# Will this change to a Trainium2 kernel pass its check?

The kernel runs 3 model parts in a row (loftr, wavlm, wan) on the 8 cores of one Trainium2 chip. It is written with Tile and Bass and kept as a source tree under src/, which a build step joins into one file. The check builds it, runs it in the instruction-level simulator with the race detector on, and compares the outputs with a reference. The source before the change passes.

## The change

~~~diff
--- a/src/schedule.py
+++ b/src/schedule.py
@@ -149,12 +149,15 @@
     x.scatter(*((flat(n[f"n_parts{c}"]), flat(n[f"n_part{c}"])) for c in range(4)))
     wan.finish(h, k, n)
     yall = [n[f"n_yall{b}"] for b in range(2)]
-    x.direct([y[:, :, :] for y in yall], lambda rank: [(y[:, rank, :], n[f"n_ynat{b}"][:, :]) for b, y in enumerate(yall)],
-             lambda rank: [0], "root")
+    def rows_of(rank):
+        top = rank // 4 * 64
+        return [(y[top : top + 64, rank % 4, :], n[f"n_ynat{b}"][:, :]) for b, y in enumerate(yall)]
+    x.direct([y[:, :, :] for y in yall], rows_of, lambda rank: [0], "root")
     x.settle_all()
     for b, y in enumerate(yall):
-        dst = outs[2][:, b * 768 : b * 768 + 768].rearrange("(r p) f -> p r f", p=NA)
-        (nc.sync, nc.scalar)[b].dma_start(out=dst, in_=y[:, :, :])
+        for group, queue in enumerate((nc.sync, nc.scalar)):
+            dst = outs[2][group * 256 : group * 256 + 256, b * 768 : b * 768 + 768].rearrange("(r p) f -> p r f", p=NA)
+            queue.dma_start(out=dst, in_=y[group * 64 : group * 64 + 64, :, :])
 def run(tc, ins, outs):
     p = Program(tc, ins, outs)
     loftr_layer(p)
--- a/src/wan/plan.py
+++ b/src/wan/plan.py
@@ -73,7 +73,7 @@
     ("n_zero", [128, 768], BF16, "AC", 36864),
     ("n_ynat0", [64, 768], BF16, "AC", 3072),
     ("n_ynat1", [64, 768], BF16, "AC", 4608),
-    ("n_yall0", [64, 8, 768], BF16, "WM", 0),
-    ("n_yall1", [64, 8, 768], BF16, "AC", 6144),
+    ("n_yall0", [128, 4, 768], BF16, "WM", 0),
+    ("n_yall1", [128, 4, 768], BF16, "WM", 6144),
 ]
 
~~~

## Review

The change moves n_yall1 from region AC at 6144 to region WM at 6144 and makes both n_yall tiles 128 partitions by 4 slots. Which files and lines of src/ name n_yall, n_ynat, NA, or the region WM?

~~~text
$ grep -rnE 'n_yall|n_ynat|"WM"|\bNA\b' src
src/wan/layer.py:105:            ins = h.nc.gpsimd.memset(t[f"n_yall{b}"][:, :, :], 0.0)
src/wan/close.py:21:        act.up(nc.scalar.copy(t[f"n_ynat{b}"][:, :], view))
src/wan/close.py:22:        act.holds(t[f"n_ynat{b}"], at=act.n)
src/wan/plan.py:14:    ("n_wckv", [128, 12, 384], BF16, "WM", 18432),
src/wan/plan.py:20:    ("n_kvs2", [128, 2, 2, 192], BF16, "WM", 12288),
src/wan/plan.py:21:    ("n_kv2g", [128, 8, 2, 2, 192], BF16, "WM", 0),
src/wan/plan.py:22:    ("n_k2T", [128, 12, 256], BF16, "WM", 12288),
src/wan/plan.py:40:    ("n_cs", [128, 2, 768], BF16, "WM", 24576),
src/wan/plan.py:49:    ("n_pT", [128, 4, 768], BF16, "WM", 18432),
src/wan/plan.py:71:    ("n_hid", [112, 5, 512], BF16, "WM", 18432),
src/wan/plan.py:74:    ("n_ynat0", [64, 768], BF16, "AC", 3072),
src/wan/plan.py:75:    ("n_ynat1", [64, 768], BF16, "AC", 4608),
src/wan/plan.py:76:    ("n_yall0", [64, 8, 768], BF16, "WM", 0),
src/wan/plan.py:77:    ("n_yall1", [64, 8, 768], BF16, "AC", 6144),
src/schedule.py:10:from src.loftr.config import NA, NB
src/schedule.py:36:        self.y0, self.y1 = Rows(nc, "y0_all", NA + NB, BF16), Rows(nc, "y1_all", NA, BF16)
src/schedule.py:68:    wavlm.project(h, s, k, w, l["l_y"], l["l_y"][:, :, 0:NA])
src/schedule.py:82:    wavlm.close_attention(h, k, w, l["l_y"], l["l_y"][:, :, 0:NA])
src/schedule.py:143:        y0.store(nc.sync, outs[0][0 : 8 * NA, :], 0, NA)
src/schedule.py:144:        y0.store(nc.sync, outs[0][8 * NA :, :], NA, NB)
src/schedule.py:151:    yall = [n[f"n_yall{b}"] for b in range(2)]
src/schedule.py:152:    x.direct([y[:, :, :] for y in yall], lambda rank: [(y[:, rank, :], n[f"n_ynat{b}"][:, :]) for b, y in enumerate(yall)],
src/schedule.py:156:        dst = outs[2][:, b * 768 : b * 768 + 768].rearrange("(r p) f -> p r f", p=NA)
src/loftr/states.py:3:from src.loftr.config import KT, N, NA
src/loftr/states.py:16:    for block, (r0, r1) in enumerate(((0, NA), (NA, N))):
src/loftr/config.py:4:NA, NB = 64, 16
src/loftr/config.py:5:N = NA + NB
src/loftr/project.py:5:from src.loftr.config import B_A, EPS, G_A, KT, N, NA
src/loftr/project.py:66:        for name, cols in (("l_qa", slice(0, NA)), ("l_qb", slice(NA, N))):
src/loftr/plan.py:22:    ("l_qa", [128, 12, 128], BF16, "WM", 0),
src/loftr/plan.py:23:    ("l_qb", [128, 12, 128], BF16, "WM", 3072),
src/loftr/plan.py:30:    ("l_sm", [80, 12, 128], BF16, "WM", 6144),
src/loftr/loads.py:2:from src.loftr.config import N, NA, NB
src/loftr/loads.py:9:        s.load(t["l_xrow"][0:NA, :], x[bass.ds(me * NA, NA), :], t["l_xrow"]),
src/loftr/loads.py:10:        s.load(t["l_xrow"][NA:N, :], x[bass.ds(me * NB + 512, NB), :], t["l_xrow"]),
src/loftr/attend.py:3:from src.loftr.config import KT, N, NA
src/loftr/attend.py:13:            for name, cols in (("l_qa", slice(0, NA)), ("l_qb", slice(NA, N))):
~~~

The grep listed the n_yall lines: plan.py 76 and 77, a memset at src/wan/layer.py line 105, and schedule.py 151; schedule.py 152 and 156 came up for n_ynat and NA. n_ynat0 at 3072 and n_ynat1 at 4608 are 1536 apart, which equals 768 times 2, so offsets are likely bytes. The memset writes both n_yall tiles before peers write into them. Which engine and which waits order that memset, and what comes just before and after it in the layer?

~~~text
$ cat -n src/wan/layer.py | sed -n '60,125p'
60	        h.dve.holds(*_names(t, "kq", "bslot"), k["vecs2"], *h.bank[0:6])
61	def values_rope(h, k, t):
62	    with h.section("wan_rope"):
63	        done = []
64	        for i, slot in enumerate((KA, KB, QA, QB)):
65	            done.append(rope.rotate(
66	                h, k, t, at=qkv.AT[slot], n=qkv.WIDTH[slot], bank=h.bank[Wan.PROJECTED[i]], buffer=i % 2, free=done[i - 2] if i > 1 else 0,
67	                table=512 if slot == QB else 0))
68	        qkv.values(h, t)
69	        h.pe.holds(*_names(t, "ng", "wf", "kq"), k["swap"], *h.bank[0:4], *h.bank[6:8])
70	        h.act.holds(t["n_v"], *h.bank[6:8])
71	        h.dve.holds(*_names(t, "kq", "cs", "t1", "t2", "rot"), *h.bank[0:4])
72	def self_attention(h, k, t):
73	    with h.section("wan_selfatt"):
74	        keys, rq = selfatt.scales(h, k, t)
75	        selfatt.attention(h, k, t, keys, rq)
76	        h.pe.holds(*_names(t, "sg", "rot", "p", "v", "pT"), k["ones"], k["ident"], *h.bank)
77	        h.act.holds(*_names(t, "rk", "rq", "p", "neg", "tot", "pT", "send", "bslot"), *h.bank)
78	        h.dve.holds(*_names(t, "rk", "rq", "rot", "p", "neg", "tot", "pT", "send", "bslot"), k["percore"], *h.bank)
79	def zeros(h, t):
80	    with h.section("wan_zeros"):
81	        h.nc.gpsimd.memset(t["n_zero"][:, :], 0.0)
82	        h.pool.up(h.nc.gpsimd.memset(t["n_q2p"][:, :, 1:3, :], 0.0))
83	        h.pool.holds(t["n_q2p"], t["n_zero"])
84	def token_stages(h, k, t, w):
85	    with h.section("wan_tokens"):
86	        x2b = output.output(h, k, t, w["w_y"][:, :, :])
87	        normed = crosskv.normal_keys(h, k, t)
88	        q = queries.queries(h, k, t, x2b)
89	        keys = crosskv.turn_keys(h, k, t, [h.bank[b] for b in Wan.KEYS_TURNED], normed)
90	        cmix = cross.cross(h, k, t, q, keys)
91	        x3b = cross.cross_output(h, k, t, cmix)
92	        norm.second_norm(h, k, t, x3b)
93	        h.table(GELU)
94	        h.pe.holds(*_names(t, "mixB", "bias", "x2b", "sq", "q2p", "k2T", "p2", "pT2", "kv2g", "cmix", "wco0", "wco1", "wco2", "wco3", "x3b"))
95	        h.pe.holds(k["pick64"], k["ones"], k["ident"], *h.bank)
96	        h.act.holds(*_names(t, "x2", "x2b", "sq", "rs", "p2", "neg", "tot", "pT2", "cmix", "x3", "x3b", "c", "n", "mods", "kv2g", "junk", "r2", "gg", "k2T"), *h.bank)
97	        h.dve.holds(*_names(t, "mixB", "x2", "mods", "q2p", "rs", "neg", "tot", "p2", "pT2", "cmix", "x3", "c", "n", "kv2g", "gg", "r2", "k2T"), w["w_y"], k["vecs2"], *h.bank)
98	def feed_forward(h, k, t):
99	    with h.section("wan_ffn"):
100	        bias = k["vecs2"][:, B_UP : B_UP + 5]
101	        x = _names(t, *(f"hg{c}" for c in range(4)))
102	        have = ffn.up(h, x=x, w=t["n_wup"], bias=bias, hid=t["n_hid"], tiles=UP_TILES, rows=UP_ROWS, banks=h.bank)
103	        h.pool.wait(h.act, have[0])
104	        for b in range(2):
105	            ins = h.nc.gpsimd.memset(t[f"n_yall{b}"][:, :, :], 0.0)
106	        h.pool.up(ins)
107	        h.pool.holds(*_names(t, "yall0", "yall1"))
108	        part = _names(t, *(f"part{c}" for c in range(4)))
109	        ffn.down(h, hid=t["n_hid"], w=t["n_wdown"], part=part, tiles=UP_TILES, rows=UP_ROWS, banks=h.bank, have=have, reuse=UP_TILES)
110	        h.pe.holds(*x, *_names(t, "wup", "wdown", "hid"), *h.bank)
111	        h.act.holds(t["n_hid"], k["vecs2"], *h.bank)
112	        h.dve.holds(*h.bank)
113	def finish(h, k, t):
114	    with h.section("wan_finish"):
115	        close.finish(h, k, t)
116	        h.pe.holds(*_names(t, "parts0", "parts1", "parts2", "parts3", "bias", "y"), k["pick64"], k["ident"], *h.bank[0:4])
117	        h.act.holds(*_names(t, "x2", "y"), *h.bank[0:4])
118	        h.dve.holds(*_names(t, "x2", "x3", "mods"), *h.bank[0:4])
~~~

Below WM byte 12288, src/wan/plan.py lists n_kv2g (line 21, 8*2*2*192*2 = 12288 bytes), which the two n_yall tiles now share; layer.py line 103 makes gpsimd wait for have[0] before the memset. What does src/schedule.py run from the wan feed-forward to the final store?

~~~text
$ cat -n src/schedule.py | sed -n '88,166p'
88	        wan_loads.mod_columns(h, s, n, ins, 1)
89	    wavlm.feed_forward(h, k, w)
90	    x.scatter(*((flat(w[f"w_parts{c}"]), flat(w[f"w_part{c}"])) for c in range(2)))
91	    wan.rope_tables(h, k, n)
92	    wan.fold(h, n, range(3, 6))
93	    wan.keep_warm(h, k, 8)
94	    with s.block(h, "stream_cq3", gate=w["w_parts1"]):
95	        wan_loads.square(s, n, ins, "cq", range(3, 4))
96	    wavlm.finish(h, k, w)
97	def wan_self_attention(p):
98	    h, s, x, k, l, w, n, ins = p.parts()
99	    wan.input_norm(h, k, n, w)
100	    x.gather((flat(n["n_ng"]), flat3(n["n_wn"])))
101	    wan.modulation(h, k, n, 1)
102	    x.gather((n["n_modg1"][:, :].rearrange("p (r c) -> p r c", r=8), n["n_msend1"][:, :]))
103	    wan.keep_warm(h, k, 10)
104	    with s.block(h, "stream_cq1", gate=n["n_ng"]):
105	        wan_loads.square(s, n, ins, "cq", range(0, 3))
106	        wan_loads.square(s, n, ins, "o", range(0, 1))
107	    wan.queries_keys(h, k, n)
108	    x.gather((n["n_sg"][:, :], n["n_srow"][:, :]), pattern="R p f -> S (R p) f")
109	    wan.values_rope(h, k, n)
110	    wan.keep_warm(h, k, 6, bank=5)
111	    with s.block(h, "stream_co", gate=n["n_sg"]):
112	        wan_loads.square(s, n, ins, "o", range(1, 4))
113	    wan.self_attention(h, k, n)
114	    x.scatter((flat(n["n_recv"]), flat(n["n_send"])))
115	    source = n["n_kvs2"][:, :, :, :].rearrange("p t a c -> p (t a c)")
116	    x.gather((n["n_kv2g"][:, :, :, :, :].rearrange("p r t a c -> p r (t a c)"), source), stream="quiet")
117	    x.settle("quiet")
118	def wan_tokens(p):
119	    h, s, x, k, l, w, n, ins = p.parts()
120	    nc = h.nc
121	    y0, y1 = p.y0, p.y1
122	    wan.keep_warm(h, k, 14)
123	    wan.spread_rest(h, n)
124	    wan.zeros(h, n)
125	    wavlm.rows_out(h, k, w)
126	    with s.block(h, "stream_last", gate=n["n_recv"]):
127	        wan_loads.square(s, n, ins, "co", range(0, 4))
128	    wan.token_stages(h, k, n, w)
129	    with s.block(h, "stream_ffn", small=[s.bias]):
130	        wan_loads.feed_forward(s, n, ins)
131	        for rows in (y0, y1):
132	            rows.clear(s.bias, nc.sync, n["n_zero"])
133	def wan_end(p):
134	    h, s, x, k, l, w, n, ins = p.parts()
135	    nc = h.nc
136	    tc, outs, y0, y1 = p.tc, p.outs, p.y0, p.y1
137	    x.gather(*((flat(n[f"n_hg{c}"]), flat3(n[f"n_h3{c}"])) for c in range(4)))
138	    x.after(n["n_hg3"][:, :, :, :])
139	    y0.send(x, l["l_ynat"])
140	    y1.send(x, w["w_ynat"])
141	    gate = nc.sync.keepalive_nop([nc.sync.lower_ap(n["n_hg3"][:, :, :, :])])
142	    with tc.issue_after(gate.ins):
143	        y0.store(nc.sync, outs[0][0 : 8 * NA, :], 0, NA)
144	        y0.store(nc.sync, outs[0][8 * NA :, :], NA, NB)
145	        y1.store(nc.sync, outs[1][:, :])
146	    wan.keep_warm(h, k, 12)
147	    x.settle_all()
148	    wan.feed_forward(h, k, n)
149	    x.scatter(*((flat(n[f"n_parts{c}"]), flat(n[f"n_part{c}"])) for c in range(4)))
150	    wan.finish(h, k, n)
151	    yall = [n[f"n_yall{b}"] for b in range(2)]
152	    x.direct([y[:, :, :] for y in yall], lambda rank: [(y[:, rank, :], n[f"n_ynat{b}"][:, :]) for b, y in enumerate(yall)],
153	             lambda rank: [0], "root")
154	    x.settle_all()
155	    for b, y in enumerate(yall):
156	        dst = outs[2][:, b * 768 : b * 768 + 768].rearrange("(r p) f -> p r f", p=NA)
157	        (nc.sync, nc.scalar)[b].dma_start(out=dst, in_=y[:, :, :])
158	def run(tc, ins, outs):
159	    p = Program(tc, ins, outs)
160	    loftr_layer(p)
161	    wavlm_layer(p)
162	    wan_self_attention(p)
163	    wan_tokens(p)
164	    wan_end(p)
~~~

Which file and lines define direct, settle_all, scatter, the arena placement, and the holds and wait methods that guard these tiles?

~~~text
$ grep -rnE 'def (direct|settle_all|settle|scatter|holds|wait|up|place|claim|alloc|tile|take|free|gather)\b|^class |WM' src
src/wan/plan.py:14:    ("n_wckv", [128, 12, 384], BF16, "WM", 18432),
src/wan/plan.py:20:    ("n_kvs2", [128, 2, 2, 192], BF16, "WM", 12288),
src/wan/plan.py:21:    ("n_kv2g", [128, 8, 2, 2, 192], BF16, "WM", 0),
src/wan/plan.py:22:    ("n_k2T", [128, 12, 256], BF16, "WM", 12288),
src/wan/plan.py:40:    ("n_cs", [128, 2, 768], BF16, "WM", 24576),
src/wan/plan.py:49:    ("n_pT", [128, 4, 768], BF16, "WM", 18432),
src/wan/plan.py:71:    ("n_hid", [112, 5, 512], BF16, "WM", 18432),
src/wan/plan.py:76:    ("n_yall0", [64, 8, 768], BF16, "WM", 0),
src/wan/loads.py:8:    def up(dst, src):
src/wavlm/qkv.py:19:    def up(dst, src):
src/schedule.py:22:class Program:
src/common/arena.py:3:SIZES = dict(W1=73728, W2=46080, WM=27648, WF=9216, CK=16384, AC=38912)
src/common/arena.py:11:class Arena:
src/common/arena.py:17:    def place(self, name, shape, dtype, region, offset=0):
src/common/banks.py:1:class Loftr:
src/common/banks.py:16:class Wavlm:
src/common/banks.py:22:class Wan:
src/common/stream.py:4:class Stream:
src/common/lanes.py:3:class Lane:
src/common/lanes.py:6:    def up(self, ins, by=1):
src/common/lanes.py:13:    def wait(self, lane, count):
src/common/lanes.py:16:    def holds(self, *tensors, at=None):
src/common/lanes.py:18:class Hands:
src/common/root.py:1:class Rows:
src/common/ffn.py:4:def up(h, *, x, w, bias, hid, tiles, rows, banks):
src/common/exchange.py:7:class Exchange:
src/common/exchange.py:10:    def settle_all(self):
src/common/exchange.py:13:    def settle(self, stream):
src/common/exchange.py:43:    def gather(self, *pairs, pattern=GATHER, stream=None):
src/common/exchange.py:45:    def scatter(self, *pairs, pattern=SCATTER):
src/common/exchange.py:52:    def direct(self, outs, parcels, targets, stream):
src/loftr/project.py:40:    def wait(tile, kk):
src/loftr/plan.py:22:    ("l_qa", [128, 12, 128], BF16, "WM", 0),
src/loftr/plan.py:23:    ("l_qb", [128, 12, 128], BF16, "WM", 3072),
src/loftr/plan.py:30:    ("l_sm", [80, 12, 128], BF16, "WM", 6144),
src/build.py:43:class Module:
src/build.py:181:    def place(name):
~~~

The schedule showed a direct exchange on the root stream, then settle_all, then two stores on nc.sync and nc.scalar. The grep put direct, settle and settle_all in src/common/exchange.py. How does direct send each parcel, and what memory does it declare?

~~~text
$ cat -n src/common/exchange.py | sed -n '1,80p'
1	from contextlib import ExitStack
2	from src.common.direct import send_all
3	ALL = [list(range(8))]
4	RING = 8
5	STREAMS = 3
6	GATHER, SCATTER, ROWS = "R p f -> S p R f", "R p S f -> S p R f", "R (S p) f -> S (R p) f"
7	class Exchange:
8	    def __init__(self, tc):
9	        self.tc, self.last, self.open, self.taken, self.turn = tc, None, {}, 0, 0
10	    def settle_all(self):
11	        for stream in list(self.open):
12	            self.settle(stream)
13	    def settle(self, stream):
14	        if stream in self.open:
15	            cc, slot, count, sources, _ = self.open.pop(stream)
16	            cc.wait_inc(slot, count, acquire_for_writing=sources, block_collective=True)
17	    def _take(self, slots, stream):
18	        self.settle(stream)
19	        self.taken += slots
20	        for other in [o for o, sends in self.open.items() if self.taken - sends[-1] > RING]:
21	            self.settle(other)
22	    def _sends(self, pairs, stream=None, **how):
23	        tc = self.tc
24	        if stream is None:
25	            stream = self.turn % STREAMS
26	            self.turn += 1
27	        with ExitStack() as stack:
28	            if self.last is not None:
29	                stack.enter_context(tc.issue_after(self.last))
30	            self._take(len(pairs) + 1, stream)
31	            outs = [dst for dst, _ in pairs]
32	            cc = stack.enter_context(tc.collective(replica_groups=ALL, shared_outs=outs, sems=len(pairs) + 1, stream=stream))
33	            *slots, sent = cc.sems
34	            incs = [
35	                cc.remote_dma_broadcast_einops(dst, src, remote_sem=got, local_sem=sent, **how)
36	                for got, (dst, src) in zip(slots, pairs)
37	            ]
38	            for got, inc, (dst, _) in zip(slots, incs, pairs):
39	                cc.wait_inc(got, inc, acquire=[dst])
40	            own = tc.nc.gpsimd.remote_dma_broadcast_local_sem_inc * len(pairs)
41	            self.open[stream] = (cc, sent, own, [src for _, src in pairs], self.taken - len(pairs) - 1)
42	            self.last = cc.last_trigger.ins
43	    def gather(self, *pairs, pattern=GATHER, stream=None):
44	        self._sends(pairs, stream=stream, repeat=pattern)
45	    def scatter(self, *pairs, pattern=SCATTER):
46	        self._sends(pairs, rearrange=pattern)
47	    def after(self, arrived):
48	        pool = self.tc.nc.gpsimd
49	        with self.tc.issue_after(self.last):
50	            gate = pool.keepalive_nop([pool.lower_ap(arrived)])
51	        self.last = gate.ins
52	    def direct(self, outs, parcels, targets, stream):
53	        tc = self.tc
54	        with ExitStack() as stack:
55	            if self.last is not None:
56	                stack.enter_context(tc.issue_after(self.last))
57	            self._take(len(outs) + 1, stream)
58	            cc = stack.enter_context(tc.collective(
59	                replica_groups=ALL, shared_outs=outs, sems=len(outs) + 1, stream=stream, alternate_barrier_sems=True))
60	            send_all(tc, cc, parcels, targets, outs)
~~~

The grep put Arena.place and the region sizes in src/common/arena.py, with WM 27648 bytes. How does it place a tile, and does it release an earlier tile?

~~~text
$ cat -n src/common/arena.py | sed -n '1,50p'
1	from concourse import mybir
2	BF16, F32 = mybir.dt.bfloat16, mybir.dt.float32
3	SIZES = dict(W1=73728, W2=46080, WM=27648, WF=9216, CK=16384, AC=38912)
4	def region_starts():
5	    at, out = 0, {}
6	    for name, size in SIZES.items():
7	        out[name] = at
8	        at += size
9	    return out, at
10	STARTS, TOTAL = region_starts()
11	class Arena:
12	    def __init__(self, nc):
13	        self.nc = nc
14	        self.base = -(-nc.sbuf_base // 32) * 32
15	        self.fence = nc.alloc_sbuf_tensor("arena", [128, TOTAL], mybir.dt.uint8, align_bytes=32)
16	        self.placed = {}
17	    def place(self, name, shape, dtype, region, offset=0):
18	        size = mybir.dt.size(dtype)
19	        for n in shape[1:]:
20	            size *= n
21	        assert offset % 32 == 0 and offset + size <= SIZES[region], (name, offset, size, region)
22	        t = self.nc.alloc_sbuf_tensor_at(name, list(shape), dtype, offset=self.base + STARTS[region] + offset)
23	        self.placed[name] = t
24	        return t
25	    def plan(self, rows):
26	        return {name: self.place(name, shape, dtype, region, offset) for name, shape, dtype, region, offset in rows}
~~~

The grep put Lane.up, wait and holds in src/common/lanes.py. What do holds and wait issue, and what do they make a tile release wait for?

~~~text
$ cat -n src/common/lanes.py | sed -n '1,60p'
1	from contextlib import contextmanager
2	LN_EXP, GELU = "natural_log_exp_and_others", "gelu_apprx_tanh_and_others"
3	class Lane:
4	    def __init__(self, tc, engine, name):
5	        self.e, self.sem, self.n, self.held = engine, tc.alloc_semaphore(name), 0, []
6	    def up(self, ins, by=1):
7	        ins.then_inc(self.sem, by)
8	        self.n += by
9	        return self.n
10	    def then(self, ins):
11	        self.wait(self, self.up(ins))
12	        return self.n
13	    def wait(self, lane, count):
14	        if count:
15	            self.e.wait_ge(lane.sem, count)
16	    def holds(self, *tensors, at=None):
17	        self.held.append((at, [t[:] for t in tensors]))
18	class Hands:
19	    def __init__(self, tc):
20	        self.tc, self.nc = tc, tc.nc
21	        nc = tc.nc
22	        self.pe, self.act, self.dve, self.pool = (
23	            Lane(tc, e, n) for e, n in ((nc.tensor, "pe"), (nc.scalar, "act"), (nc.vector, "dve"), (nc.gpsimd, "pool"))
24	        )
25	        self.sp = Lane(tc, nc.sync, "sp")
26	        self.lanes = [self.pe, self.act, self.dve, self.pool, self.sp]
27	        self._me = {}
28	        self.bank = [nc.alloc_psum_tensor(f"bank{i}", [128, 512]) for i in range(8)]
29	    def me(self, engine):
30	        key = str(engine.engine)
31	        if key not in self._me:
32	            self._me[key] = engine.partition_id()
33	        return self._me[key]
34	    def table(self, name):
35	        self.nc.scalar.preload_act_table_set(name)
36	    @contextmanager
37	    def section(self, name, extra=()):
38	        done = {}
39	        lanes = [*self.lanes, *extra]
40	        for lane in lanes:
41	            lane.n, lane.held = 0, []
42	        with self.tc.tile_critical(name=name, done=done):
43	            yield
44	            for lane in lanes:
45	                assert lane.n or not lane.held, f"{name}: {lane.sem} holds tensors but never counts"
46	                if lane.n:
47	                    done[(lane.sem, lane.n)] = []
48	                for at, tensors in lane.held:
49	                    done.setdefault((lane.sem, at or lane.n), []).extend(tensors)
~~~

direct (exchange.py lines 52 to 60) hands the parcels to send_all of src/common/direct.py; place checks that the tile fits its region, allocates it at a fixed offset and records it, without releasing an earlier tile, and lanes.py declares per-engine counts. What lines does src/common/direct.py hold?

~~~text
$ grep -rnE . src/common/direct.py
1:from concourse import mybir
2:from concourse.libnrt import PhysicalAddress, get_dma_mask_from_physical, logical_to_physical_core_id
3:NODE = 128
4:def physical(arm, rank):
5:    return logical_to_physical_core_id(arm.logical - arm.logical % 8 + rank)
6:def engines(arm, src, dst):
7:    return get_dma_mask_from_physical(physical(arm, src), physical(arm, dst))
8:def arrivals(arm, rank, targets):
9:    return sum(bin(engines(arm, s, rank)).count("1") for s in range(8) if rank in targets(s))
10:def send_all(tc, cc, parcels, targets, outs):
11:    *slots, sent = cc.sems
12:    for arm in tc.SwitchCoreId([mybir.EngineType.Pool], n=NODE):
13:        rank = arm.logical % 8
14:        count = 0
15:        for got, (dst, src) in zip(slots, parcels(rank)):
16:            for to in targets(rank):
17:                pa = PhysicalAddress.from_phys(physical(arm, to), node_id=0)
18:                mask = engines(arm, rank, to)
19:                cc.remote_dma(dst, src, remote_sem=got, local_sem=sent, pid=pa.pnc, routing_id=pa.rid, dma_engine_mask=mask)
20:                count += bin(mask).count("1")
21:        if count:
22:            cc.wait_inc(sent, count, acquire_for_writing=[src for _, src in parcels(rank)], block_collective=True)
23:        else:
24:            cc.wait_entry_barrier(synchronizes=outs)
25:        total = arrivals(arm, rank, targets)
26:        for got, out in zip(slots, outs):
27:            if total:
28:                cc.wait_inc(got, total, acquire=[out])
~~~

direct.py line 19 sends every parcel with remote_dma under a mask of DMA engines, and waits count the mask bits. Which lines of src/ touch n_kv2g, whose bytes 0 to 12287 of WM the two n_yall tiles now share?

~~~text
$ grep -rnE 'kv2g|kvs2' src
src/wan/cross.py:35:                        bank[row : row + width, i * N : i * N + N], lhsT=t["n_kv2g"][:, core, rt, 1, c : c + width], rhs=q,
src/wan/layer.py:94:        h.pe.holds(*_names(t, "mixB", "bias", "x2b", "sq", "q2p", "k2T", "p2", "pT2", "kv2g", "cmix", "wco0", "wco1", "wco2", "wco3", "x3b"))
src/wan/layer.py:96:        h.act.holds(*_names(t, "x2", "x2b", "sq", "rs", "p2", "neg", "tot", "pT2", "cmix", "x3", "x3b", "c", "n", "mods", "kv2g", "junk", "r2", "gg", "k2T"), *h.bank)
src/wan/layer.py:97:        h.dve.holds(*_names(t, "mixB", "x2", "mods", "q2p", "rs", "neg", "tot", "p2", "pT2", "cmix", "x3", "c", "n", "kv2g", "gg", "r2", "k2T"), w["w_y"], k["vecs2"], *h.bank)
src/wan/crosskv.py:35:        lane.holds(t["n_kvs2"], at=lane.up(copy(t["n_kvs2"][:, tt, :, :], bank[:, 0:384].rearrange("p (a c) -> p a c", a=2))))
src/wan/crosskv.py:40:    return t["n_kv2g"][:, :, tt, 0, :]
src/wan/plan.py:20:    ("n_kvs2", [128, 2, 2, 192], BF16, "WM", 12288),
src/wan/plan.py:21:    ("n_kv2g", [128, 8, 2, 2, 192], BF16, "WM", 0),
src/schedule.py:115:    source = n["n_kvs2"][:, :, :, :].rearrange("p t a c -> p (t a c)")
src/schedule.py:116:    x.gather((n["n_kv2g"][:, :, :, :, :].rearrange("p r t a c -> p r (t a c)"), source), stream="quiet")
~~~

n_kv2g is read at src/wan/cross.py line 35 and through crosskv.py line 40. Which engines read the key view of n_kv2g, and are their counts under the holds of layer.py lines 94 to 97?

~~~text
$ cat -n src/wan/crosskv.py | sed -n '25,85p'
25	        nc.tensor.matmul(out, lhsT=k["ones"][0:1, :], rhs=t["n_bckv"][0:1, :], start=True, stop=False)
26	        for kk in range(12):
27	            ins = nc.tensor.matmul(out, lhsT=t["n_memT"][:, kk, tt * 128 : tt * 128 + 128], rhs=t["n_wckv"][:, kk, :], start=False, stop=kk == 11)
28	        counts.append(pe.up(ins))
29	    return counts
30	def store(h, t, banks, counts):
31	    nc, act, dve = h.nc, h.act, h.dve
32	    for tt, bank in enumerate(banks):
33	        lane, copy = (act, nc.scalar.copy) if tt else (dve, nc.vector.tensor_copy)
34	        lane.wait(h.pe, counts[tt])
35	        lane.holds(t["n_kvs2"], at=lane.up(copy(t["n_kvs2"][:, tt, :, :], bank[:, 0:384].rearrange("p (a c) -> p a c", a=2))))
36	def pieces(head):
37	    core, at = divmod(head * 128, 192)
38	    return [(core, at, 128, 0)] if at <= 64 else [(core, at, 64, 0), (core + 1, 0, 64, 64)]
39	def _rows(t, tt):
40	    return t["n_kv2g"][:, :, tt, 0, :]
41	def normal_keys(h, k, t):
42	    nc, act, dve = h.nc, h.act, h.dve
43	    for tt in range(2):
44	        junk = t["n_junk"][:, :].rearrange("p (r c) -> p r c", r=8)
45	        act.then(nc.scalar.activation(junk, _rows(t, tt), ACT.Square, accum_out=t["n_r2"][:, tt : tt + 1]))
46	    dve.wait(act, norms.rsqrt(h, t["n_r2"][:, :], t["n_r2"][:, :], 1.0 / D, EPS))
47	    for tt in range(2):
48	        ins = nc.vector.tensor_scalar(_rows(t, tt), _rows(t, tt), t["n_r2"][:, tt : tt + 1], None, ALU.mult)
49	    return dve.up(ins)
50	def turn_keys(h, k, t, banks, normed):
51	    have = []
52	    nc, pe, act, dve = h.nc, h.pe, h.act, h.dve
53	    vecs = k["vecs2"]
54	    pe.wait(dve, normed)
55	    act.wait(dve, dve.up(nc.vector.tensor_tensor(t["n_gg"][:, :], vecs[:, G_CQ : G_CQ + 12], vecs[:, G_CK : G_CK + 12], ALU.mult)))
56	    dve.wait(dve, dve.n)
57	    for b, bank in enumerate(banks):
58	        view = bank[:, :].bitcast(BF16)
59	        for i in range(4):
60	            head = b * 4 + i
61	            for tt in range(2):
62	                for core, c, width, row in pieces(head):
63	                    out = view[row : row + width, i * 256 + tt * 128 : i * 256 + tt * 128 + 128]
64	                    ins = nc.tensor.transpose(out, _rows(t, tt)[:, core, c : c + width], k["ident"][:, :])
65	        turned = pe.up(ins)
66	        lane = act if b % 2 else dve
67	        lane.wait(pe, turned)
68	        for i in range(4):
69	            head = b * 4 + i
70	            out, src, g = t["n_k2T"][:, head, :], view[:, i * 256 : i * 256 + 256], t["n_gg"][:, head : head + 1]
71	            if lane is act:
72	                ins = nc.scalar.activation(out, src, ACT.Copy, scale=g)
73	            else:
74	                ins = nc.vector.tensor_scalar(out, src, g, None, ALU.mult)
75	        have.append((lane, lane.up(ins)))
76	    return have
~~~

In crosskv.py, act (line 45), dve (48) and PE (64) read n_kv2g, each under the holds of layer.py lines 94, 96 and 97. n_kv2g values are read by PE in src/wan/cross.py at line 35, within the rows that end before the feed-forward. Does that matmul come before the last PE count of its section?

~~~text
$ cat -n src/wan/cross.py | sed -n '20,70p'
20	            )
21	        return ins
22	    done = attend.weights(
23	        h, k, score=score, banks=[h.bank[b] for b in Wan.CROSS_SCORES], p=t["n_p2"], pT=t["n_pT2"], neg=t["n_neg"], total=t["n_tot"], turn_banks=[h.bank[b] for b in Wan.CROSS_TURNED],
24	        fill=filler(h, k, h.bank[Wan.SPARE_CROSS]),
25	    )
26	    for part in range(2):
27	        bank = h.bank[Wan.CROSS_MIX[part]]
28	        pe.wait(*done[part])
29	        for i in range(6):
30	            head = part * 6 + i
31	            for rt in range(2):
32	                q = t["n_pT2"][:, (head // 2) * 2 + rt, (head % 2) * N : (head % 2) * N + N]
33	                for core, c, width, row in pieces(head):
34	                    ins = nc.tensor.matmul(
35	                        bank[row : row + width, i * N : i * N + N], lhsT=t["n_kv2g"][:, core, rt, 1, c : c + width], rhs=q,
36	                        start=rt == 0, stop=rt == 1, skip_group_check=True,
37	                    )
38	        mixed = pe.up(ins)
39	        lane, copy = (act, nc.scalar.copy) if part else (dve, nc.vector.tensor_copy)
40	        lane.wait(pe, mixed)
41	        have.append((lane, lane.up(copy(t["n_cmix"][:, part * 6 : part * 6 + 6, :], tiles(bank)))))
42	    return have
43	def cross_output(h, k, t, cmix):
44	    nc, pe, act, dve = h.nc, h.pe, h.act, h.dve
45	    done = matmul.square(
46	        h, banks=[h.bank[b] for b in Wan.OUTPUT], w=quarters(t, "co"), x=t["n_cmix"], bias=t["n_bias"][:, 2, :], pick=k["pick64"],
47	        ready=halves(lambda c: pe.wait(*c), cmix))
48	    x3b = []
49	    for b in range(2):
50	        cols = slice(6 * b, 6 * b + 6)
51	        dve.wait(pe, done[b])
52	        x3 = dve.up(nc.vector.tensor_tensor(t["n_x3"][:, cols, :], tiles(h.bank[Wan.OUTPUT[b]]), t["n_x2"][:, cols, :], ALU.add))
53	        act.wait(dve, x3)
54	        x3b.append(act.up(nc.scalar.copy(t["n_x3b"][:, cols, :], t["n_x3"][:, cols, :])))
55	    return x3b
~~~

The slots of n_yall0 and n_yall1 still start at multiples of 768*2 = 1536 bytes in WM, as the old n_yall0 slots did, and 6144 = 4*1536.

## Verdict

1. The change: each n_yall tile becomes 128 partitions by 4*768*2 = 6144 bytes, at WM 0 and 6144. Rank r lands in partitions (r // 4)*64 onward, slot r % 4. Together they fill the 12288 bytes the old n_yall0 used, now on 128 partitions.
2. Shared bytes: the rows in WM below 12288 are l_qa, l_qb, l_sm and n_kv2g (plan rows). n_kv2g is read by act (crosskv.py 45), dve (48) and PE (64, cross.py 35); layer.py 94, 96 and 97 hold it on all three counts. The memset at layer.py 105 therefore follows them. l_* belong to the first layer; their holds were not read, so that part stays open but weighs little.
3. Arrivals: direct (exchange.py 58 and 59) declares both tiles in shared_outs; the memset covers both whole tiles, and on rank 0, where arrivals are due, wait_inc acquires each (direct.py 27 and 28). The change edits none of these lines.
4. Counts: the waits of direct.py count mask bits (lines 9, 20, 22, 25 and 28), and no partition enters these sums. Whether remote_dma itself sets a rule on partitions was not read, so this risk weighs most.
5. Stores: group g, slot r, partition g*64+p goes to row g*256+r*64+p = rank*64+p. Row halves are disjoint, so the queues do not overlap.
6. Slot starts remain multiples of 1536. Likely outcome: passes.

Forecast: passes.

## The check

~~~text
tile_stack_loftr_wavlm_wan.py: 46 modules, 2168 lines
Relative error of output 0 in the simulator: 3.018e-03
Relative error of output 1 in the simulator: 8.437e-03
Relative error of output 2 in the simulator: 8.076e-03
1 passed
~~~

## What the pass rests on

The check passed with output 2 at 8.076e-03, which does not show which guard carried it. The memset at src/wan/layer.py line 105 now spans 128 partitions, and each core stores both n_yall halves. Which lines of lib/concourse raise the read check that names conflicting or uninitialized bytes?

~~~text
$ grep -rnE 'potentially conflicting|uninitialized (memory|read|bytes|data)|ninitialized' lib/concourse
(library or docs, not printed)
~~~

The grep showed switches named check_uninitialized_reads in timeline_sim.py and bass_interp_rust.pyi, but not the line that raises the message. With the memset of src/wan/layer.py line 105 cut to partitions 0 to 63, do the stores of partitions 64 to 127 on cores that receive nothing fail the read check?

The memset at src/wan/layer.py line 105 makes n_yall the last writer of all 128 partitions on every core. Core 0 alone is a target of direct, so on cores 1 to 7 the memset is what fills both tiles. Partitions 64 to 127 are new with the change; before, n_kv2g was gathered into those bytes of WM 0 to 12287. With the memset on partitions 0 to 63, the nc.scalar stores on cores 1 to 7 should read bytes that belong to n_kv2g, a bad read.

~~~diff
--- a/src/wan/layer.py
+++ b/src/wan/layer.py
@@ -102,7 +102,7 @@
         have = ffn.up(h, x=x, w=t["n_wup"], bias=bias, hid=t["n_hid"], tiles=UP_TILES, rows=UP_ROWS, banks=h.bank)
         h.pool.wait(h.act, have[0])
         for b in range(2):
-            ins = h.nc.gpsimd.memset(t[f"n_yall{b}"][:, :, :], 0.0)
+            ins = h.nc.gpsimd.memset(t[f"n_yall{b}"][0:64, :, :], 0.0)
         h.pool.up(ins)
         h.pool.holds(*_names(t, "yall0", "yall1"))
         part = _names(t, *(f"part{c}" for c in range(4)))
~~~

Bad read: on cores among 1 to 7 (workers 2 to 8) the final store from partitions 64 to 127 of n_yall0 or n_yall1 stops on bytes potentially conflicting with n_kv2g. The build passes.

~~~text
tile_stack_loftr_wavlm_wan.py: 46 modules, 2168 lines
E   concourse.bass_interp.WorkerFailure: Worker process crashed during simulation: 2 (exit code 1), 3 (exit code 1), 4 (exit code 1), 5 (exit code 1), 6 (exit code 1), 7 (exit code 1), 8 (exit code 1)
E   Worker 2 raised RuntimeError: Attempt to read data for sbuf tensor timed_kernel/n_yall0_277 (id: 190) accessed memory that's potentially conflicting with
E     - timed_kernel/n_kv2g_219 (debug: Some(OpDebugInfo(OpDebugInfoData { op_name: None, tensorizer_id: None, filename: Some("tile_stack_loftr_wavlm_wan.py"), lineno: Some(25), bass_funcname: Some("common_arena__Arena.place"), kernel_name: Some("test_tile_stack_loftr_wavlm_wan:timed_kernel"), 
E    [len(self.mem_ids) = 191]
E   caused by RuntimeError: in instruction I-6067: OpDebugInfo(OpDebugInfoData { op_name: None, tensorizer_id: None, filename: Some("tile_stack_loftr_wavlm_wan.py"), lineno: Some(2143), bass_funcname: Some("schedule__wan_end"), kernel_name: Some("test_tile_stack_loftr_wavlm_wan:timed_kernel"), 
E   (The other workers' errors are in this exception's `raised`, and on stderr.)
1 failed
~~~

## Why

The changed kernel passes with both n_yall tiles in bytes 0 to 12287 of region WM, which n_kv2g also uses. In src/wan/layer.py line 105 the memset takes each whole tile, so it covers the new partitions 64 to 127. The direct exchange in wan_end sends parcels to rank 0 alone, yet every core runs the final stores. With the memset cut to partitions 0 to 63, workers 2 to 8 crashed; worker 2's message, the only one printed, names a read of n_yall0 in wan_end, potentially conflicting with n_kv2g. That run bears out the memset's coverage; the runs do not isolate the holds on n_kv2g, the arrival waits or the store queues. In these runs the final stores held where the memset covered the whole n_yall tiles, and worker 2's read of n_yall0 failed where it covered half the partitions.

Read before the verdict: src/wan/layer.py:60-125, src/schedule.py:88-166, src/common/exchange.py:1-80, src/common/arena.py:1-50, src/common/lanes.py:1-60, src/wan/crosskv.py:25-85, src/wan/cross.py:20-70.
